# Will this change to a Trainium2 kernel pass its check?

The kernel runs 3 model parts in a row (beit, qwen317, starcoder3) on the 8 cores of one Trainium2 chip. It is written with Tile and Bass and kept as a source tree under src/, which a build step joins into one file. The check builds it, runs it in the instruction-level simulator with the race detector on, and compares the outputs with a reference. The source before the change passes.

## The change

~~~diff
--- a/src/beit/attention.py
+++ b/src/beit/attention.py
@@ -26,7 +26,7 @@
     return k.t.bp[:, u // 2 % 2, u % 2, :]
 def turn(k, n, u, e):
     k.nc.tensor.wait_ge(k.s.sp, u + 1)
-    flip(k, n, probs(k, u), 5)
+    flip(k, n, probs(k, u), range(5))
     (by_act if e else by_dve)(k, k.t.bpts[:, e, :], narrow16(k, n)[:, :640], (k.s.pn, n + 1), k.s.fn[n % 4])
 def mix(k, n, n0):
     nc, s, t = k.nc, k.s, k.t
--- a/src/beit/mlp.py
+++ b/src/beit/mlp.py
@@ -42,7 +42,7 @@
     nc.scalar.wait_ge(s.pn, n + 1)
     nc.scalar.activation(k.t.bhr[:, i % 2, :], narrow(k, n), AF.Gelu_apprx_tanh).then_inc(s.fn[n % 4], 1)
 def turn(k, at, i, made, copy=by_dve):
-    project.turn(k, at.n, k.t.bhr[:, i % 2, :], 4, k.t.bhidt[:, i % 2, :], (k.s.fn[made % 4], made // 4 + 1), copy)
+    project.turn(k, at.n, k.t.bhr[:, i % 2, :], range(4), k.t.bhidt[:, i % 2, :], (k.s.fn[made % 4], made // 4 + 1), copy)
     return at._replace(n=at.n + 1)
 def down(k, at, m, i, turned, sent, halves=(0, 1)):
     t = k.t
--- a/src/beit/qkv.py
+++ b/src/beit/qkv.py
@@ -72,7 +72,7 @@
 def turn_heads(k, m, n, made):
     nc, s, t = k.nc, k.s, k.t
     nc.tensor.wait_ge(s.fn[made % 4], made // 4 + 1)
-    flip(k, n, t.bqkv[:, m, :256], 2)
+    flip(k, n, t.bqkv[:, m, :256], range(2))
     nc.scalar.wait_ge(s.pn, n + 1)
     for e in range(2):
         rows = slice(64 * e, 64 * e + 64)
--- a/src/common/matmul.py
+++ b/src/common/matmul.py
@@ -9,12 +9,12 @@
 def accumulate_begin(k, out, left, right, n):
     for j in range(n):
         k.nc.tensor.matmul(out, left(j), right(j), start=j == 0, stop=False)
-def flip(k, n, rows, count):
+def flip(k, n, rows, blocks):
     nc, s = k.nc, k.s
     bank = narrow16(k, n)
     nc.tensor.wait_ge(s.fn[n % 4], n // 4)
-    for i in range(count):
-        last = nc.tensor.transpose(bank[:, i * 128:i * 128 + 128], rows[:, i * 128:i * 128 + 128], k.t.ident[:])
+    for i, b in enumerate(blocks):
+        last = nc.tensor.transpose(bank[:, i * 128:i * 128 + 128], rows[:, b * 128:b * 128 + 128], k.t.ident[:])
     last.then_inc(s.pn, 1)
 def fold(k, n, parts, chunks):
     nc, s = k.nc, k.s
--- a/src/common/project.py
+++ b/src/common/project.py
@@ -1,17 +1,22 @@
 from src.common.arena import narrow16, wide
 from src.common.evac import by_act, by_dve
-from src.common.matmul import accumulate, flip
-def turn(k, n, rows, count, out, ready, copy=by_dve):
+from src.common.matmul import accumulate, accumulate_begin, flip
+def turn(k, n, rows, blocks, out, ready, copy=by_dve):
     k.nc.tensor.wait_ge(*ready)
-    flip(k, n, rows, count)
-    copy(k, out, narrow16(k, n)[:, :128 * count], (k.s.pn, n + 1), k.s.fn[n % 4])
-def down(k, w, left, right, n, out, after=(), halves=(0, 1)):
+    flip(k, n, rows, blocks)
+    copy(k, out[:, 128 * blocks[0]:128 * blocks[-1] + 128], narrow16(k, n)[:, :128 * len(blocks)], (k.s.pn, n + 1), k.s.fn[n % 4])
+def down(k, w, left, right, n, out, after=(), halves=(0, 1), early=0, between=None):
     nc, s = k.nc, k.s
+    part = lambda h: slice(512 * h, 512 * h + 512)
+    if 0 in halves:
+        nc.tensor.wait_ge(s.fw[w % 2], 2 * (w // 2))
+    if early:
+        for h in halves:
+            accumulate_begin(k, wide(k, w)[:, part(h)], left, lambda c: right(c, part(h)), early)
+        between()
     for h in halves:
-        if h == 0:
-            nc.tensor.wait_ge(s.fw[w % 2], 2 * (w // 2))
-        cols = slice(512 * h, 512 * h + 512)
-        accumulate(k, wide(k, w)[:, cols], left, lambda c: right(c, cols), n).then_inc(s.pw, 1)
+        cols = part(h)
+        accumulate(k, wide(k, w)[:, cols], left, lambda c: right(c, cols), n, first=early).then_inc(s.pw, 1)
         for gate in after:
             (nc.scalar if h else nc.vector).wait_ge(*gate)
         (by_act if h else by_dve)(k, out[:, cols], wide(k, w)[:, cols], (s.pw, 2 * w + 1 + h), s.fw[w % 2])
--- a/src/common/rows.py
+++ b/src/common/rows.py
@@ -1,14 +1,14 @@
-from src.common.arena import narrow
+from src.common.arena import narrow16
 def rows(k, at, y, out, ready, copies):
     nc, s = k.nc, k.s
     _, t, c = y.shape
     nc.tensor.wait_ge(*ready)
-    for i in range(c // 4):
-        n, h, half = at.n + i, i // 2, i % 2
+    for h in range(c // 8):
+        n = at.n + h
         nc.tensor.wait_ge(s.fn[n % 4], n // 4)
         for j in range(8):
-            last = nc.tensor.matmul(narrow(k, n)[:t, j::8], y[:, :, h * 8 + j], k.t.ident[:, 64 * half:64 * half + 64], start=True, stop=True)
+            last = nc.tensor.transpose(narrow16(k, n)[:t, j::8], y[:, :, h * 8 + j], k.t.ident[:])
         last.then_inc(s.pn, 1)
-        copies[i % 2](k, out[:, i * 512:i * 512 + 512], narrow(k, n)[:t, :], (s.pn, n + 1), s.fn[n % 4])
-    return at._replace(n=at.n + c // 4)
+        copies[h % 2](k, out[:, h * 1024:h * 1024 + 1024], narrow16(k, n)[:t, :], (s.pn, n + 1), s.fn[n % 4])
+    return at._replace(n=at.n + c // 8)
 
--- a/src/common/stream.py
+++ b/src/common/stream.py
@@ -18,7 +18,8 @@
 def by_features(dst, w, h):
     rows = w.rearrange("(h p j) n -> h j p n", p=128, j=8)
     return [(dst[:, j, :], rows[h, j]) for j in range(8)]
-def by_rows(dst, w, block):
-    rows, cols = w.rearrange("(c p) n -> c p n", p=128), slice(1024 * block, 1024 * block + 1024)
-    return [(dst[:, c, cols], rows[c, :, cols]) for c in range(rows.shape[0])]
+def by_rows(dst, w, block, to=None):
+    part = lambda b: slice(1024 * b, 1024 * b + 1024)
+    rows = w.rearrange("(c p) n -> c p n", p=128)
+    return [(dst[:, c, part(block if to is None else to)], rows[c, :, part(block)]) for c in range(rows.shape[0])]
 
--- a/src/order/qwen.py
+++ b/src/order/qwen.py
@@ -53,38 +53,44 @@
     at = b_mlp.down(k, at, 2, 4, turned2, 33)
     return at, done, at.w - 1
 def mlp(k, at, attention_done, beit_down):
-    nc, s, t = k.nc, k.s, k.t
+    nc, s = k.nc, k.s
     nc.sync.wait_ge(*attention_done)
     stream.issue(k, qwen.loads(k, 4, (s.got[13], 16)))
     stream.issue(k, star.loads(k, 0, ()))
     stream.issue(k, star.loads(k, 1, ((s.got[15], 16),)))
+    step, turned = [at], []
+    def turn(m, made):
+        def stage():
+            turned.append(step[0].n)
+            step[0] = q_mlp.turn(k, step[0], m, made, 0)
+        return stage
     w = at.w
     for i in range(2):
         for h in range(2):
-            q_mlp.block(k, w + i, w, 0, i, h, 13)
+            q_mlp.block(k, w + i, w, 0, i, h, 13, turn(0, w + 1) if i and h else None)
             if (i, h) == (0, 0):
-                at = q_tok.enter_sum(k, at, 1, 11)
+                step[0] = q_tok.enter_sum(k, step[0], 1, 11)
             if (i, h) == (0, 1):
                 norm.table(k)
-                at = q_tok.enter_finish(k, at, 1, 14)
-    at = q_mlp.down(k, at._replace(w=w + 2), 0, w + 1, 10)
+                step[0] = q_tok.enter_finish(k, step[0], 1, 14)
+    at = q_mlp.down(k, step[0]._replace(w=w + 2), 0, w + 1, turned[0], 10)
     q_attn.send(k, 15, 0, (at.w - 2, at.w - 1))
     nc.gpsimd.wait_ge(s.got[15], 16)
     b_mlp.send(k, 12, REST, [beit_down])
     w = at.w
     for h in range(2):
         q_mlp.block(k, w, w, 1, 0, h, 14)
-    q_mlp.block(k, w + 1, w, 1, 1, 0, 14)
+    stream.issue(k, star.loads(k, 2, ((s.pw, 2 * w + 2),)), 5)
+    stream.issue(k, star.loads(k, 3, ((s.pw, 2 * w + 4),)), 5)
     norm.table(k)
     n = at.n
-    at = s_tok.arrive_sum(k, q_tok.leave(k, at, 0, 15), 0, n)
-    step = [at]
+    step[0] = s_tok.arrive_sum(k, q_tok.leave(k, at, 0, 15), 0, n)
     def center():
         step[0] = s_tok.arrive_center(k, step[0], 0)
-    q_mlp.block(k, w + 1, w, 1, 1, 1, 14, center)
-    at = s_tok.arrive_finish(k, step[0]._replace(w=w + 2), 0, 17)
-    stream.issue(k, star.loads(k, 2, ((s.pw, 2 * at.w), (s.got[17], 16))))
-    at = q_mlp.down(k, at, 1, w + 1, 11)
+    q_mlp.block(k, w + 1, w, 1, 1, 0, 14, center)
+    step[0] = s_tok.arrive_finish(k, step[0], 0, 17)
+    q_mlp.block(k, w + 1, w, 1, 1, 1, 14, turn(1, w + 1))
+    at = q_mlp.down(k, step[0]._replace(w=w + 2), 1, w + 1, turned[1], 11)
     nc.gpsimd.wait_ge(s.sent[12], 16)
     q_attn.send(k, 16, 1, (at.w - 2, at.w - 1))
     nc.gpsimd.wait_ge(s.pw, 2 * at.w)
--- a/src/order/star.py
+++ b/src/order/star.py
@@ -8,43 +8,57 @@
 from src.starcoder3 import mlp as s_mlp, tokens as s_tok
 def mlp(k, at):
     nc, s, t = k.nc, k.s, k.t
+    step, turned = [at], []
+    def turn(m, made):
+        def stage():
+            turned.append(step[0].n)
+            step[0] = s_mlp.turn(k, step[0], m, made, 0)
+        return stage
+    def rest(m, made, more=lambda at: at):
+        def stage():
+            n = step[0].n
+            step[0] = more(s_mlp.turn(k, step[0], m, made, 1))
+            nc.tensor.wait_ge(s.fn[n % 4], n // 4 + 1)
+        return stage
+    def arrive(at):
+        n = at.n
+        return s_tok.arrive_sum(k, q_tok.leave(k, at, 1, 16), 1, n)
     w = at.w
-    for h in range(2):
-        s_mlp.block(k, w, 0, h, 17)
-    turned = at.n
-    at = s_mlp.turn(k, at._replace(w=w + 1), 0, w)
+    s_mlp.block(k, w, 0, 0, 17)
+    s_mlp.block(k, w, 0, 1, 17, turn(0, w))
     norm.table(k)
-    n = at.n
-    at = s_tok.arrive_sum(k, q_tok.leave(k, at, 1, 16), 1, n)
-    y1_done = (s.fn[n % 4], n // 4 + 1)
     for eng in (nc.scalar, nc.vector):
         for x in (15, 16):
             eng.wait_ge(s.sent[x], 16)
     nc.gpsimd.wait_ge(s.credit[1], 16)
+    y1_done = (s.fn[(step[0].n + 1) % 4], (step[0].n + 1) // 4 + 1)
+    at = s_mlp.down(k, step[0]._replace(w=w + 1), 0, 0, turned[0], 21, between=rest(0, w, arrive))
+    at = step[0]._replace(w=at.w)
+    at = s_mlp.down(k, at, 0, 1, turned[0], 22, (0,))
     at = s_tok.arrive_center(k, at, 1)
-    at = s_mlp.down(k, at, 0, 0, turned, 21)
+    at = s_mlp.down(k, at, 0, 1, turned[0], 22, (1,))
+    at = s_mlp.down(k, at, 0, 2, turned[0], 23, (0,))
     at = s_tok.arrive_finish(k, at, 1, 18)
-    for i in (1, 2):
-        at = s_mlp.down(k, at, 0, i, turned, 21 + i)
+    at = s_mlp.down(k, at, 0, 2, turned[0], 23, (1,))
     at = b_mlp.leave(k, at, (12,), REST, 0)
     at = rows(k, at, t.by[:], t.brows[:], (s.nd, at.dve), (by_act, by_dve))
-    y0 = (at.n - 2, at.n - 1)
-    at = rows(k, at, t.qy[:], t.qrows[:32, :2048], y1_done, (by_act, by_dve))
-    for n in (at.n - 4, at.n - 3):
-        nc.scalar.wait_ge(s.fn[n % 4], n // 4 + 1)
+    at = rows(k, at, t.qy[:], t.qrows[:32, :2048], y1_done, (by_dve, by_act))
+    n = at.n - 2
+    nc.scalar.wait_ge(s.fn[n % 4], n // 4 + 1)
     nc.scalar.copy(t.qrows[:32, 2048:], t.qrows[:32, :1024]).then_inc(s.res2, 1)
-    for n in (*y0, *range(at.n - 4, at.n)):
+    for n in range(at.n - 3, at.n):
         nc.gpsimd.wait_ge(s.fn[n % 4], n // 4 + 1)
     first.send(k, [((), 19, first.rows_of(k.y[0]), t.brows[:]), ((), 20, first.rows_of(k.y[1]), t.qrows[:32, :2048])])
     w = at.w
-    for h in range(2):
-        s_mlp.block(k, w, 1, h, 18)
+    step[0] = at
+    s_mlp.block(k, w, 1, 0, 18)
+    s_mlp.block(k, w, 1, 1, 18, turn(1, w))
     landed(k, nc.tensor, "sbias")
     nc.tensor.wait_ge(s.res2, 1)
-    turned = at.n
-    at = s_mlp.turn(k, at._replace(w=w + 1), 1, w)
-    for i in range(3):
-        at = s_mlp.down(k, at, 1, i, turned, 24 + i)
+    at = s_mlp.down(k, step[0]._replace(w=w + 1), 1, 0, turned[1], 24, between=rest(1, w))
+    at = step[0]._replace(w=at.w)
+    for i in (1, 2):
+        at = s_mlp.down(k, at, 1, i, turned[1], 24 + i)
     pieces = []
     for m in range(2):
         for i in range(3):
--- a/src/qwen317/mlp.py
+++ b/src/qwen317/mlp.py
@@ -24,14 +24,22 @@
         nc.vector.wait_ge(s.fw[w_gate % 2], 2 * (w_gate // 2) + 2)
         nc.vector.wait_ge(s.pw, 2 * w + 1 + h)
         nc.vector.tensor_tensor(t.qhr[:, m, cols], t.qact[:, m, cols], bank, op=OP.mult).then_inc(s.fw[w % 2], 1)
-def down(k, at, m, made, sent):
-    nc, s, t, n = k.nc, k.s, k.t, at.n
-    project.turn(k, n, t.qhr[:, m, :], 6, t.qhidt[:, m, :], (s.fw[made % 2], 2 * (made // 2) + 2))
-    nc.tensor.wait_ge(s.fn[n % 4], n // 4 + 1)
+def turn(k, at, m, made, piece):
+    project.turn(k, at.n, k.t.qhr[:, m, :], (range(4), range(4, 6))[piece], k.t.qhidt[:, m, :], (k.s.fw[made % 2], 2 * (made // 2) + 1 + piece))
+    return at._replace(n=at.n + 1)
+def down(k, at, m, made, turned, sent):
+    nc, s, t = k.nc, k.s, k.t
+    step = [at]
+    def rest():
+        n = step[0].n
+        step[0] = turn(k, step[0], m, made, 1)
+        nc.tensor.wait_ge(s.fn[n % 4], n // 4 + 1)
+    nc.tensor.wait_ge(s.fn[turned % 4], turned // 4 + 1)
     for i in range(2):
         base = 1024 * i
         landed(k, nc.tensor, f"qdown{i}")
         project.down(k, at.w + i, lambda c: t.qhidt[:, m, c * 128:c * 128 + 128],
-                     lambda c, cols: t.qdown_w[:, c, base + cols.start:base + cols.stop], 6, part(k, m)[:, base:base + 1024], ((s.sent[sent], 16),))
-    return at._replace(n=n + 1, w=at.w + 2)
+                     lambda c, cols: t.qdown_w[:, c, base + cols.start:base + cols.stop], 6, part(k, m)[:, base:base + 1024], ((s.sent[sent], 16),),
+                     early=4 * (i == 0), between=rest)
+    return step[0]._replace(w=at.w + 2)
 
--- a/src/qwen317/qkv.py
+++ b/src/qwen317/qkv.py
@@ -38,7 +38,7 @@
 def turn(k, at, m):
     n = at.n
     k.nc.tensor.wait_ge(k.s.rd, 3 * m + 3)
-    flip(k, n, k.t.qrot[:, m, :], 3)
+    flip(k, n, k.t.qrot[:, m, :], range(3))
     by_dve(k, k.t.qkt[:, :, m * 128:m * 128 + 128], narrow16(k, n)[:, :384].rearrange("p (h q) -> p h q", h=3), (k.s.pn, n + 1), k.s.fn[n % 4])
     return at._replace(n=n + 1)
 
--- a/src/starcoder3/mlp.py
+++ b/src/starcoder3/mlp.py
@@ -1,11 +1,11 @@
 from src.common import exchange, project
 from src.common.arena import wide
-from src.common.matmul import accumulate
+from src.common.matmul import accumulate, accumulate_begin
 from src.common.stream import landed
 from src.common.types import AF
 from src.starcoder3.config import CHUNKS
 from src.starcoder3.plan import up_weight
-def block(k, w, m, h, x):
+def block(k, w, m, h, x, between=None):
     nc, s, t = k.nc, k.s, k.t
     a, b = (0, 512, 768)[h:h + 2]
     bank, cols = wide(k, w)[:, a:b], slice(a, b)
@@ -13,21 +13,27 @@
         nc.tensor.wait_ge(s.got[x], 16)
         landed(k, nc.tensor, "sup0", "sup1")
         nc.tensor.wait_ge(s.fw[w % 2], 2 * (w // 2))
-    accumulate(k, bank, lambda j: (t.shall0, t.shall1)[m][:, :, j], lambda j: up_weight(k, j, cols), CHUNKS, t.srow[:, cols]).then_inc(s.pw, 1)
+    left, right, first = lambda j: (t.shall0, t.shall1)[m][:, :, j], lambda j: up_weight(k, j, cols), 0
+    if between is not None:
+        first = CHUNKS // 2
+        accumulate_begin(k, bank, left, right, first)
+        between()
+    accumulate(k, bank, left, right, CHUNKS, t.srow[:, cols], first).then_inc(s.pw, 1)
     nc.scalar.wait_ge(s.pw, 2 * w + 1 + h)
     nc.scalar.activation(t.shr[:, m, cols], bank, AF.Gelu_apprx_tanh).then_inc(s.fw[w % 2], 1)
-def turn(k, at, m, made):
-    project.turn(k, at.n, k.t.shr[:, m, :], 6, k.t.shidt[:, m, :], (k.s.fw[made % 2], 2 * (made // 2) + 2))
+def turn(k, at, m, made, piece):
+    project.turn(k, at.n, k.t.shr[:, m, :], (range(4), range(4, 6))[piece], k.t.shidt[:, m, :], (k.s.fw[made % 2], 2 * (made // 2) + 1 + piece))
     return at._replace(n=at.n + 1)
-def down(k, at, m, i, turned, x):
+def down(k, at, m, i, turned, x, halves=(0, 1), between=None):
     nc, s, t, w = k.nc, k.s, k.t, at.w
-    landed(k, nc.tensor, f"sdown{i}")
-    nc.tensor.wait_ge(s.fn[turned % 4], turned // 4 + 1)
-    base = 1024 * i
-    project.down(k, w, lambda c: t.shidt[:, m, c * 128:c * 128 + 128],
-                 lambda c, cols: t.sdown_w[:, c, base + cols.start:base + cols.stop], 6, t.spart[:, m, base:base + 1024])
-    nc.gpsimd.wait_ge(s.fw[w % 2], 2 * (w // 2) + 2)
-    piece = slice(1024 * i, 1024 * i + 1024)
-    exchange.scatter(k, x, t.sgot[:, m:m + 1, piece], t.spart[:, m:m + 1, piece])
-    return at._replace(w=w + 1)
+    weight, piece = getattr(t, f"sdown{i}_w"), slice(1024 * i, 1024 * i + 1024)
+    if 0 in halves:
+        landed(k, nc.tensor, f"sdown{i}")
+        nc.tensor.wait_ge(s.fn[turned % 4], turned // 4 + 1)
+    project.down(k, w, lambda c: t.shidt[:, m, c * 128:c * 128 + 128], lambda c, cols: weight[:, c, cols], 6,
+                 t.spart[:, m, piece], halves=halves, early=4 * (between is not None), between=between)
+    if 1 in halves:
+        nc.gpsimd.wait_ge(s.fw[w % 2], 2 * (w // 2) + 2)
+        exchange.scatter(k, x, t.sgot[:, m:m + 1, piece], t.spart[:, m:m + 1, piece])
+    return at._replace(w=w + (1 in halves))
 
--- a/src/starcoder3/plan.py
+++ b/src/starcoder3/plan.py
@@ -8,7 +8,7 @@
     *stack(17_664, 0, 9, ("pick", [33, 32], BF)),
     *stack(Q, 4, 7, ("sup0_w", [128, 16, 768], BF)),
     *stack(arena.BEIT_W + 12_288, 5, 7, ("sup1_w", [128, 8, 768], BF)),
-    *stack(Q + 24_576, 6, 7, ("sdown_w", [128, 6, 3072], BF)),
+    *stack(Q + 24_576, 6, 7, *((f"sdown{i}_w", [128, 6, 1024], BF) for i in range(3))),
     *stack(A + 10_240, 5, 6, ("shall0", [128, 128, 24], BF)),
     *stack(A + 24_576, 5, 7, ("shall1", [128, 128, 24], BF)),
     *stack(A + 37_376, 5, 7, ("sx", [128, 32, 24], F32), ("shs", [128, 32, 24], BF)),
@@ -29,8 +29,8 @@
         yield "sup1", by_features(t.sup1_w, up, 2), None
         yield "sbias", [(t.qrows[32:33, :], k.ins["starcoder3_b_down"][:].unsqueeze(0))], None
     else:
-        for i in range(3):
-            yield f"sdown{i}", by_rows(t.sdown_w, k.ins["starcoder3_w_down"], i), None
+        for i in ((0, 1), (2,))[part - 2]:
+            yield f"sdown{i}", by_rows(getattr(t, f"sdown{i}_w"), k.ins["starcoder3_w_down"], i, 0), None
 def up_weight(k, j, cols):
     return k.t.sup0_w[:, j, cols] if j < 16 else k.t.sup1_w[:, j - 16, cols]
 
~~~

## Review

The diff splits sdown_w into three tiles in src/starcoder3/plan.py and moves their loads earlier, dropping the wait on s.got[17]. This look asks where the three tiles lie, what shares their place, and which loads are issued in which part.

~~~text
$ cat -n src/starcoder3/plan.py | sed -n '1,45p'
1	from src.common import arena
2	from src.common.arena import stack
3	from src.common.stream import by_features, by_rows
4	from src.common.types import BF, F32
5	A, Q = arena.ACTS, arena.QWEN_W
6	ROWS = [
7	    *stack(14_848, 0, 9, ("srow", [1, 768], BF)),
8	    *stack(17_664, 0, 9, ("pick", [33, 32], BF)),
9	    *stack(Q, 4, 7, ("sup0_w", [128, 16, 768], BF)),
10	    *stack(arena.BEIT_W + 12_288, 5, 7, ("sup1_w", [128, 8, 768], BF)),
11	    *stack(Q + 24_576, 6, 7, ("sdown_w", [128, 6, 3072], BF)),
12	    *stack(A + 10_240, 5, 6, ("shall0", [128, 128, 24], BF)),
13	    *stack(A + 24_576, 5, 7, ("shall1", [128, 128, 24], BF)),
14	    *stack(A + 37_376, 5, 7, ("sx", [128, 32, 24], F32), ("shs", [128, 32, 24], BF)),
15	    *stack(Q + 86_016, 6, 7, ("shr", [128, 2, 768], BF)),
16	    *stack(A, 7, 7, ("spart", [128, 2, 3072], BF), ("shidt", [128, 2, 768], BF)),
17	    *stack(A + 42_752, 7, 7, ("srows", [16, 6, 1024], BF)),
18	    *stack(Q + 73_728, 7, 7, ("sgot", [128, 2, 3072], BF)),
19	    *stack(arena.BEIT_W, 7, 7, *((f"sout{i}", [128, 1024], BF) for i in range(6))),
20	]
21	UNDER_OUT = ("qact", "qhr", "qhidt", "bqkv_w", "bo_w", "bup_w", "bdown_w", "sup1_w")
22	def loads(k, part, gates):
23	    up, t = k.ins["starcoder3_w_up"], k.t
24	    for gate in gates:
25	        k.nc.sync.wait_ge(*gate)
26	    if part == 0:
27	        yield "sup0", [d for h in range(2) for d in by_features(t.sup0_w[:, 8 * h:8 * h + 8, :], up, h)], None
28	    elif part == 1:
29	        yield "sup1", by_features(t.sup1_w, up, 2), None
30	        yield "sbias", [(t.qrows[32:33, :], k.ins["starcoder3_b_down"][:].unsqueeze(0))], None
31	    else:
32	        for i in range(3):
33	            yield f"sdown{i}", by_rows(t.sdown_w, k.ins["starcoder3_w_down"], i), None
34	def up_weight(k, j, cols):
35	    return k.t.sup0_w[:, j, cols] if j < 16 else k.t.sup1_w[:, j - 16, cols]
~~~

sup0_w takes Q to Q+24_576 and the three sdown tiles take 12_288 bytes each from Q+24_576 to Q+61_440, the old range; shr starts at Q+86_016. shidt lies in phase 7, while turn now writes it earlier. Following arena.stack and arena.QWEN_W from this file: how do phases and bases work, and how are banks mapped?

~~~text
$ cat -n src/common/arena.py | sed -n '1,70p'
1	from types import SimpleNamespace
2	from src.common.types import BF, F32
3	SBUF = 212_640
4	FIXED, BEIT_W, ACTS, QWEN_W = 0, 18_432, 43_008, 113_664
5	def stack(offset, born, dies, *items):
6	    rows = []
7	    for name, shape, dtype in items:
8	        size = 4 if dtype is F32 else 2
9	        for d in shape[1:]:
10	            size *= d
11	        rows.append((name, shape, dtype, offset, -(-size // 32) * 32, born, dies))
12	        offset += -(-size // 32) * 32
13	    return rows
14	def check(rows):
15	    for i, (name, _, _, at, size, born, dies) in enumerate(rows):
16	        assert at + size <= SBUF, (name, at + size)
17	        for other, _, _, at2, size2, born2, dies2 in rows[:i]:
18	            assert name != other and (at + size <= at2 or at2 + size2 <= at or dies < born2 or dies2 < born), (name, other)
19	def place(nc, base, rows):
20	    check(rows)
21	    return SimpleNamespace(**{name: nc.alloc_sbuf_tensor_at(name, shape, dtype, offset=base + at) for name, shape, dtype, at, *_ in rows})
22	def wide(k, w):
23	    return k.psum[:, w % 2 * 1024:w % 2 * 1024 + 1024]
24	def narrow(k, n):
25	    b = 4 + n % 4
26	    return k.psum[:, b * 512:b * 512 + 512]
27	def narrow16(k, n):
28	    return narrow(k, n).bitcast(BF)
~~~

The same plan file gives sdown and shidt their offsets relative to Q and A. Which other tiles are placed relative to the Qwen weight region, at what offsets and phases, over the whole of src/?

~~~text
$ grep -rnE 'stack\(|QWEN_W|PHASE|phase' src
src/starcoder3/plan.py:5:A, Q = arena.ACTS, arena.QWEN_W
src/starcoder3/plan.py:7:    *stack(14_848, 0, 9, ("srow", [1, 768], BF)),
src/starcoder3/plan.py:8:    *stack(17_664, 0, 9, ("pick", [33, 32], BF)),
src/starcoder3/plan.py:9:    *stack(Q, 4, 7, ("sup0_w", [128, 16, 768], BF)),
src/starcoder3/plan.py:10:    *stack(arena.BEIT_W + 12_288, 5, 7, ("sup1_w", [128, 8, 768], BF)),
src/starcoder3/plan.py:11:    *stack(Q + 24_576, 6, 7, ("sdown_w", [128, 6, 3072], BF)),
src/starcoder3/plan.py:12:    *stack(A + 10_240, 5, 6, ("shall0", [128, 128, 24], BF)),
src/starcoder3/plan.py:13:    *stack(A + 24_576, 5, 7, ("shall1", [128, 128, 24], BF)),
src/starcoder3/plan.py:14:    *stack(A + 37_376, 5, 7, ("sx", [128, 32, 24], F32), ("shs", [128, 32, 24], BF)),
src/starcoder3/plan.py:15:    *stack(Q + 86_016, 6, 7, ("shr", [128, 2, 768], BF)),
src/starcoder3/plan.py:16:    *stack(A, 7, 7, ("spart", [128, 2, 3072], BF), ("shidt", [128, 2, 768], BF)),
src/starcoder3/plan.py:17:    *stack(A + 42_752, 7, 7, ("srows", [16, 6, 1024], BF)),
src/starcoder3/plan.py:18:    *stack(Q + 73_728, 7, 7, ("sgot", [128, 2, 3072], BF)),
src/starcoder3/plan.py:19:    *stack(arena.BEIT_W, 7, 7, *((f"sout{i}", [128, 1024], BF) for i in range(6))),
src/qwen317/plan.py:9:    *stack(4_160, 0, 9, ("qvec", [128, 80], BF), ("qvecf", [128, 80], F32), ("qms", [128, 2, 3], F32), ("qy", [128, 32, 16], BF)),
src/qwen317/plan.py:10:    *stack(arena.QWEN_W, 0, 3, ("qqkv_w", [128, 16, 512], BF), ("qo_w", [128, 2, 2048], BF)),
src/qwen317/plan.py:11:    *stack(arena.QWEN_W + 24_576, 0, 5, ("qgu_w", [128, 2, 16, 768], BF)),
src/qwen317/plan.py:12:    *stack(arena.QWEN_W + 73_728, 4, 5, ("qdown_w", [128, 6, 2048], BF)),
src/qwen317/plan.py:13:    *stack(arena.QWEN_W + 73_728, 2, 3, ("qn", [128, 2, 3, 128], F32), ("qsw", [128, 2, 3, 128], F32), ("qrot", [128, 2, 384], BF),
src/qwen317/plan.py:16:    *stack(arena.QWEN_W + 93_184, 0, 3, ("qgs", [128, 2, 2, 128], F32)),
src/qwen317/plan.py:17:    *stack(A + 62_720, 0, 3, ("qcg", [128, 2, 3, 128], F32), ("qsg", [128, 2, 3, 128], F32), ("qcs", [128, 2, 2, 64], BF), ("qg", [128, 2, 128], BF)),
src/qwen317/plan.py:18:    *stack(A + 62_720, 5, 9, ("qrows", [33, 3072], BF)),
src/qwen317/plan.py:19:    *stack(6_144, 2, 3, ("qz", [128, 256, 8], BF)),
src/qwen317/plan.py:20:    *stack(A + 42_752, 4, 5, ("qhall", [128, 256, 16], BF)),
src/qwen317/plan.py:21:    *stack(A + 50_944, 2, 5, ("qhs", [128, 32, 16], BF), ("qzs", [128, 32, 8], BF)),
src/qwen317/plan.py:22:    *stack(A + 52_480, 2, 6, ("qx", [128, 32, 16], F32)),
src/qwen317/plan.py:23:    *stack(A + 16_384, 3, 6, ("qgot", [128, 2, 2048], BF)),
src/qwen317/plan.py:24:    *stack(A + 30_720, 3, 6, ("qpart0", [128, 2048], BF)),
src/qwen317/plan.py:25:    *stack(A + 6_144, 3, 6, ("qpart1", [128, 2048], BF)),
src/qwen317/plan.py:26:    *stack(arena.BEIT_W, 5, 5, ("qact", [128, 2, 768], F32), ("qhr", [128, 2, 768], BF), ("qhidt", [128, 2, 768], BF)),
src/common/arena.py:4:FIXED, BEIT_W, ACTS, QWEN_W = 0, 18_432, 43_008, 113_664
src/common/arena.py:5:def stack(offset, born, dies, *items):
src/common/consts.py:3:ROWS = stack(
src/common/consts.py:6:) + stack(13_824, 0, 9, ("zeros", [128, 512], BF))
src/beit/plan.py:8:    *stack(1_920, 0, 9, ("bvec", [128, 64], BF), ("bvecf", [128, 64], F32), ("lsbo", [128, 8], F32), ("lsbd", [128, 8], F32),
src/beit/plan.py:11:    *stack(arena.BEIT_W, 0, 1, ("bqkv_w", [128, 3, 8, 128], BF), ("bo_w", [128, 1024], BF)),
src/beit/plan.py:12:    *stack(arena.BEIT_W + 8_192, 0, 4, ("bup_w", [128, 8, 512], BF), ("bdown_w", [128, 4, 1024], BF)),
src/beit/plan.py:13:    *stack(arena.ACTS, 0, 0, ("bx", [128, 5, 1024], BF), ("bh0", [128, 8, 640], BF), ("bxn", [128, 2, 1024], BF)),
src/beit/plan.py:14:    *stack(arena.ACTS, 1, 2, ("bgot_r", [128, 3, 1024], BF)),
src/beit/plan.py:15:    *stack(6_144, 4, 7, ("blate", [128, 3, 1024], BF)),
(55 lines in all)
~~~

The qgu_w line of that list gives it as Q+24_576 to Q+73_728, two slices of 24_576 bytes, so sdown0_w and sdown1_w would cover slice 0 and sdown2_w half of slice 1. The list shows 40 of its 55 lines. From the calls stream.issue(..., 5) and by_rows in the diff: which engine and semaphore carries a load, and what does the 5 mean?

~~~text
$ cat -n src/common/stream.py | sed -n '1,30p'
1	from src.common.sems import LOADS
2	def issue(k, loads, depth=LOADS):
3	    nc, ring = k.nc, k.s.ld
4	    for name, dmas, gate in loads:
5	        if gate is not None:
6	            nc.sync.wait_ge(*gate)
7	        for dst, src in dmas:
8	            i = k.dmas
9	            if i >= depth:
10	                nc.sync.wait_ge(ring[(i - depth) % LOADS], 16 * ((i - depth) // LOADS + 1))
11	            nc.sync.dma_start(dst, src).then_inc(ring[i % LOADS], 16)
12	            k.dmas = i + 1
13	        k.load[name] = (k.dmas - min(len(dmas), LOADS), k.dmas)
14	def landed(k, eng, *names):
15	    for name in names:
16	        for i in range(*k.load[name]):
17	            eng.wait_ge(k.s.ld[i % LOADS], 16 * (i // LOADS + 1))
18	def by_features(dst, w, h):
19	    rows = w.rearrange("(h p j) n -> h j p n", p=128, j=8)
20	    return [(dst[:, j, :], rows[h, j]) for j in range(8)]
21	def by_rows(dst, w, block):
22	    rows, cols = w.rearrange("(c p) n -> c p n", p=128), slice(1024 * block, 1024 * block + 1024)
23	    return [(dst[:, c, cols], rows[c, :, cols]) for c in range(rows.shape[0])]
~~~

The diff gates each sdown load on s.pw counts, where old code added s.got[17]. Around the hunk in src/qwen317/mlp.py: which slice of qgu_w does each block read, and who increments s.pw and s.fw?

~~~text
$ cat -n src/qwen317/mlp.py | sed -n '1,40p'
1	from src.common import project
2	from src.common.arena import wide
3	from src.common.matmul import accumulate, accumulate_begin
4	from src.common.stream import landed
5	from src.common.types import AF, OP
6	from src.qwen317.plan import part
7	def block(k, w, w_gate, m, i, h, x, between=None):
8	    nc, s, t = k.nc, k.s, k.t
9	    a, b = (0, 512, 768)[h:h + 2]
10	    bank, cols = wide(k, w)[:, a:b], slice(a, b)
11	    if h == 0:
12	        nc.tensor.wait_ge(s.got[x], 16)
13	        landed(k, nc.tensor, *(("qwgate0", "qwgate1"), ("qwup0", "qwup1"))[i])
14	        nc.tensor.wait_ge(s.fw[w % 2], 2 * (w // 2))
15	    left, right = lambda j: t.qhall[:, m * 128:m * 128 + 128, j], lambda j: t.qgu_w[:, i, j, cols]
16	    if between is not None:
17	        accumulate_begin(k, bank, left, right, 8)
18	        between()
19	    accumulate(k, bank, left, right, 16, first=8 * (between is not None)).then_inc(s.pw, 1)
20	    if i == 0:
21	        nc.scalar.wait_ge(s.pw, 2 * w + 1 + h)
22	        nc.scalar.activation(t.qact[:, m, cols], bank, AF.Silu).then_inc(s.fw[w % 2], 1)
23	    else:
24	        nc.vector.wait_ge(s.fw[w_gate % 2], 2 * (w_gate // 2) + 2)
25	        nc.vector.wait_ge(s.pw, 2 * w + 1 + h)
26	        nc.vector.tensor_tensor(t.qhr[:, m, cols], t.qact[:, m, cols], bank, op=OP.mult).then_inc(s.fw[w % 2], 1)
27	def down(k, at, m, made, sent):
28	    nc, s, t, n = k.nc, k.s, k.t, at.n
29	    project.turn(k, n, t.qhr[:, m, :], 6, t.qhidt[:, m, :], (s.fw[made % 2], 2 * (made // 2) + 2))
30	    nc.tensor.wait_ge(s.fn[n % 4], n // 4 + 1)
31	    for i in range(2):
32	        base = 1024 * i
33	        landed(k, nc.tensor, f"qdown{i}")
34	        project.down(k, at.w + i, lambda c: t.qhidt[:, m, c * 128:c * 128 + 128],
35	                     lambda c, cols: t.qdown_w[:, c, base + cols.start:base + cols.stop], 6, part(k, m)[:, base:base + 1024], ((s.sent[sent], 16),))
36	    return at._replace(n=n + 1, w=at.w + 2)
~~~

Continuing from the hunk in src/order/qwen.py: what stands before mlp, and which steps share the sync queue with the sdown loads?

~~~text
$ cat -n src/order/qwen.py | sed -n '1,80p'
1	from src.beit import mlp as b_mlp
2	from src.beit.config import REST
3	from src.common import exchange, norm, stream
4	from src.common.warm import warm
5	from src.qwen317 import attention as q_attn, mlp as q_mlp, plan as qwen, qkv as q_qkv, tokens as q_tok
6	from src.starcoder3 import plan as star, tokens as s_tok
7	def attention(k, at, turned0, turned4):
8	    nc, s = k.nc, k.s
9	    u = at.soft
10	    at = q_qkv.product(k, at, 0, 8)
11	    at = q_qkv.rotate(k, at, 0)
12	    at = b_mlp.down(k, at, 0, 2, turned0, 2, (0,))
13	    b_mlp.table(k)
14	    one = at.n
15	    at = b_mlp.up(k, at, 1, 4)
16	    b_mlp.activate(k, 3, one, turned4)
17	    norm.table(k)
18	    n = at.n
19	    at = q_qkv.turn(k, at, 0)
20	    at = b_mlp.down(k, at, 0, 2, turned0, 2, (1,))
21	    at = q_attn.score(k, at, 0, n)
22	    at = q_qkv.product(k, at, 1, 9)
23	    n = at.n
24	    at = q_attn.turn(k, at, 0, u)
25	    turned1 = at.n
26	    at = b_mlp.turn(k, at, 3, one)
27	    at = q_attn.mix(k, at, 0, n)
28	    n = at.n - 1
29	    at = q_qkv.rotate(k, at, 1)
30	    for eng in (nc.scalar, nc.vector):
31	        for x in (5, 6):
32	            eng.wait_ge(s.sent[x], 16)
33	    at = q_attn.project(k, at, 0, n, 10)
34	    at = b_mlp.down(k, at, 1, 3, turned1, 2, (0,))
35	    n = at.n
36	    at = q_qkv.turn(k, at, 1)
37	    at = b_mlp.down(k, at, 1, 3, turned1, 2, (1,))
38	    at = q_attn.score(k, at, 1, n)
39	    b_mlp.table(k)
40	    two = at.n
41	    at = b_mlp.up(k, at, 2, 34)
42	    b_mlp.activate(k, 4, two, turned0)
43	    norm.table(k)
44	    n = at.n
45	    at = q_attn.turn(k, at, 1, u + 2)
46	    turned2 = at.n
47	    at = b_mlp.turn(k, at, 4, two)
48	    at = q_attn.mix(k, at, 1, n)
49	    n = at.n - 1
50	    at = q_tok.enter_sum(k, at, 0, 10)
51	    at = q_attn.project(k, at, 1, n, 11, lambda at: q_tok.enter_finish(k, at, 0, 13))
52	    done = (s.pw, 2 * at.w)
53	    at = b_mlp.down(k, at, 2, 4, turned2, 33)
54	    return at, done, at.w - 1
55	def mlp(k, at, attention_done, beit_down):
56	    nc, s, t = k.nc, k.s, k.t
57	    nc.sync.wait_ge(*attention_done)
58	    stream.issue(k, qwen.loads(k, 4, (s.got[13], 16)))
59	    stream.issue(k, star.loads(k, 0, ()))
60	    stream.issue(k, star.loads(k, 1, ((s.got[15], 16),)))
61	    w = at.w
62	    for i in range(2):
63	        for h in range(2):
64	            q_mlp.block(k, w + i, w, 0, i, h, 13)
65	            if (i, h) == (0, 0):
66	                at = q_tok.enter_sum(k, at, 1, 11)
67	            if (i, h) == (0, 1):
68	                norm.table(k)
69	                at = q_tok.enter_finish(k, at, 1, 14)
70	    at = q_mlp.down(k, at._replace(w=w + 2), 0, w + 1, 10)
71	    q_attn.send(k, 15, 0, (at.w - 2, at.w - 1))
72	    nc.gpsimd.wait_ge(s.got[15], 16)
73	    b_mlp.send(k, 12, REST, [beit_down])
74	    w = at.w
75	    for h in range(2):
76	        q_mlp.block(k, w, w, 1, 0, h, 14)
77	    q_mlp.block(k, w + 1, w, 1, 1, 0, 14)
78	    norm.table(k)
79	    n = at.n
80	    at = s_tok.arrive_sum(k, q_tok.leave(k, at, 0, 15), 0, n)
~~~

The stream lines show the 5 is the depth: load i waits for load i-5 on its ring semaphore and not for load i-LOADS. The first load of star part 2 may then reuse a semaphore. Open: this count, the lost s.got[17], early shidt and qhidt writes, rows. What is LOADS, and does other code pass a depth?

~~~text
$ grep -rnE 'LOADS|stream\.issue|[^_]issue\(|\bld\b|k\.dmas|dmas =' src
src/common/stream.py:1:from src.common.sems import LOADS
src/common/stream.py:2:def issue(k, loads, depth=LOADS):
src/common/stream.py:3:    nc, ring = k.nc, k.s.ld
src/common/stream.py:8:            i = k.dmas
src/common/stream.py:10:                nc.sync.wait_ge(ring[(i - depth) % LOADS], 16 * ((i - depth) // LOADS + 1))
src/common/stream.py:11:            nc.sync.dma_start(dst, src).then_inc(ring[i % LOADS], 16)
src/common/stream.py:12:            k.dmas = i + 1
src/common/stream.py:13:        k.load[name] = (k.dmas - min(len(dmas), LOADS), k.dmas)
src/common/stream.py:17:            eng.wait_ge(k.s.ld[i % LOADS], 16 * (i // LOADS + 1))
src/common/sems.py:2:LOADS = 10
src/common/sems.py:10:        ld=many("ld", LOADS),
src/order/qwen.py:58:    stream.issue(k, qwen.loads(k, 4, (s.got[13], 16)))
src/order/qwen.py:59:    stream.issue(k, star.loads(k, 0, ()))
src/order/qwen.py:60:    stream.issue(k, star.loads(k, 1, ((s.got[15], 16),)))
src/order/qwen.py:86:    stream.issue(k, star.loads(k, 2, ((s.pw, 2 * at.w), (s.got[17], 16))))
src/order/start.py:7:    stream.issue(k, beit.loads(k, 0))
src/order/start.py:22:    stream.issue(k, beit.loads(k, 1))
src/order/start.py:23:    stream.issue(k, qwen.loads(k, 0))
src/order/start.py:24:    stream.issue(k, beit.mlp_loads(k))
src/order/start.py:25:    stream.issue(k, qwen.loads(k, 1), 4)
src/order/start.py:26:    stream.issue(k, qwen.loads(k, 2, (s.got[33], 16)), 5)
src/order/start.py:27:    stream.issue(k, qwen.loads(k, 3, (s.got[9], 16)), 6)
~~~

LOADS is 10; start.py lines 25 to 27 already use depths 4, 5, 6. A heavier hazard: shall0 (A+10_240 to A+16_384) contains shidt (A+12_288 to A+15_360), and turn(0, w) now runs inside the block that reads shall0. What writes and reads shall0 and shidt over src/?

~~~text
$ grep -rnE 'shall[01]|shidt|spart|def by_dve|def by_act|s_mlp\.|CHUNKS' src
src/starcoder3/tokens.py:23:    exchange.gather(k, x, spread((t.shall0, t.shall1)[m][:]), t.shs[:, own, :].rearrange("p (m t) c -> p m (t c)", t=16))
src/starcoder3/config.py:2:CHUNKS = WIDTH // 128
src/starcoder3/mlp.py:6:from src.starcoder3.config import CHUNKS
src/starcoder3/mlp.py:16:    accumulate(k, bank, lambda j: (t.shall0, t.shall1)[m][:, :, j], lambda j: up_weight(k, j, cols), CHUNKS, t.srow[:, cols]).then_inc(s.pw, 1)
src/starcoder3/mlp.py:20:    project.turn(k, at.n, k.t.shr[:, m, :], 6, k.t.shidt[:, m, :], (k.s.fw[made % 2], 2 * (made // 2) + 2))
src/starcoder3/mlp.py:27:    project.down(k, w, lambda c: t.shidt[:, m, c * 128:c * 128 + 128],
src/starcoder3/mlp.py:28:                 lambda c, cols: t.sdown_w[:, c, base + cols.start:base + cols.stop], 6, t.spart[:, m, base:base + 1024])
src/starcoder3/mlp.py:31:    exchange.scatter(k, x, t.sgot[:, m:m + 1, piece], t.spart[:, m:m + 1, piece])
src/starcoder3/plan.py:12:    *stack(A + 10_240, 5, 6, ("shall0", [128, 128, 24], BF)),
src/starcoder3/plan.py:13:    *stack(A + 24_576, 5, 7, ("shall1", [128, 128, 24], BF)),
src/starcoder3/plan.py:16:    *stack(A, 7, 7, ("spart", [128, 2, 3072], BF), ("shidt", [128, 2, 768], BF)),
src/common/gains.py:2:def by_act(k, w, g, chunks, some):
src/common/evac.py:1:def by_act(k, out, bank, full, free):
src/common/evac.py:4:def by_dve(k, out, bank, full, free):
src/order/star.py:13:        s_mlp.block(k, w, 0, h, 17)
src/order/star.py:15:    at = s_mlp.turn(k, at._replace(w=w + 1), 0, w)
src/order/star.py:25:    at = s_mlp.down(k, at, 0, 0, turned, 21)
src/order/star.py:28:        at = s_mlp.down(k, at, 0, i, turned, 21 + i)
src/order/star.py:41:        s_mlp.block(k, w, 1, h, 18)
src/order/star.py:45:    at = s_mlp.turn(k, at._replace(w=w + 1), 1, w)
src/order/star.py:47:        at = s_mlp.down(k, at, 1, i, turned, 24 + i)
~~~

The same hazard turns on what the copy of project.turn waits for. From the import of by_dve in the project.py hunk, this look asks which engine writes the output and which semaphores gate it before the write.

~~~text
$ cat -n src/common/evac.py | sed -n '1,30p'
1	def by_act(k, out, bank, full, free):
2	    k.nc.scalar.wait_ge(*full)
3	    k.nc.scalar.copy(out, bank).then_inc(free, 1)
4	def by_dve(k, out, bank, full, free):
5	    k.nc.vector.wait_ge(*full)
6	    k.nc.vector.tensor_copy(out, bank).then_inc(free, 1)
~~~

The depth change and the shall0 overlap both depend on how the simulator judges order. This look asks what the docs say about the race detector and whether loads on one queue complete in order.

~~~text
$ grep -rnE '[Rr]ace|stale|in order|uninitiali|unwritten|FIFO' docs
(library or docs, not printed)
~~~

evac.py lines 4 to 6 gate the vector copy by pn alone, so shidt can be written while block (0, 1) still reads shall0. The docs list did not settle queue order or detector terms. From the matmul.py hunk: where does accumulate resume with first, and what waits or increments lie between?

~~~text
$ cat -n src/common/matmul.py | sed -n '1,35p'
1	from src.common.arena import narrow, narrow16
2	def accumulate(k, out, left, right, n, row=None, first=0):
3	    nc = k.nc
4	    for j in range(first, n):
5	        last = nc.tensor.matmul(out, left(j), right(j), start=j == 0, stop=j == n - 1 and row is None)
6	    if row is not None:
7	        last = nc.tensor.matmul(out, k.t.one[:], row, start=False, stop=True)
8	    return last
9	def accumulate_begin(k, out, left, right, n):
10	    for j in range(n):
11	        k.nc.tensor.matmul(out, left(j), right(j), start=j == 0, stop=False)
12	def flip(k, n, rows, count):
13	    nc, s = k.nc, k.s
14	    bank = narrow16(k, n)
15	    nc.tensor.wait_ge(s.fn[n % 4], n // 4)
16	    for i in range(count):
17	        last = nc.tensor.transpose(bank[:, i * 128:i * 128 + 128], rows[:, i * 128:i * 128 + 128], k.t.ident[:])
18	    last.then_inc(s.pn, 1)
19	def fold(k, n, parts, chunks):
20	    nc, s = k.nc, k.s
21	    sums = narrow(k, n)[:, :16 * len(parts) * chunks].rearrange("p (t c) -> p t c", c=chunks)
22	    nc.tensor.wait_ge(s.fn[n % 4], n // 4)
23	    for i, part in enumerate(parts):
24	        for c in range(chunks):
25	            h, j = divmod(c, 8)
26	            last = nc.tensor.matmul(sums[:, 16 * i:16 * i + 16, c], part[:, h * 1024 + j:h * 1024 + 1024:8], k.t.sel[:], start=True, stop=True)
27	    last.then_inc(s.pn, 1)
28	    return sums
~~~

Still open are the depth change from 10 to 5 and how the simulator names the shall0 overlap. This look asks where lib/ defines its race detection.

~~~text
$ grep -rnE '([Rr]ace (detect|condition)|detect_race|RaceDetect|stale read|uninitialized (read|memory))' lib/concourse
(library or docs, not printed)
~~~

The diff of src/starcoder3/mlp.py calls accumulate for the remaining chunks straight after between(), and matmul.py lines 2 to 11 add no wait. The lib/ list did not settle queue order. Does the check report the overlap of shall0 and shidt?

## Verdict

1. The change calls s_mlp.turn(0) inside s_mlp.block(w, 0, 1), after accumulate_begin of half of CHUNKS. Before, src/order/star.py line 15 called it after both blocks.
2. plan.py lines 12 and 16: shall0 takes A+10_240 to A+16_384 (128*24*2 = 6_144 bytes), phases 5-6. spart takes 2*3072*2 = 12_288 bytes from A, so shidt takes A+12_288 to A+15_360 in phase 7, inside shall0. arena.check compares the declared phases and cannot see the earlier write.
3. Before, project.turn waited for fw+2, the evacuation of both halves, hence after the last read of shall0. Now piece 0 waits for fw+1, the first half. The vector copy (evac.py lines 4-6) waits for pn of the transposes, then writes 1_024 bytes from A+12_288. The tensor engine goes on reading shall0[:, :, j] for the other chunks; nothing orders the two. This hazard likely fires.
4. sdown0_w and sdown1_w cover qgu_w slice 0, sdown2_w half of slice 1; the gates pw 2w+2 and 2w+4 follow their last reads for m=1. Closed.
5. Depth 5 after LOADS = 10 leaves some earlier loads of a ring semaphore unawaited. start.py lines 25-27 also pass small depths, but queue completion order was not read. Open, weighed lower.
6. The packing in rows, the y1_done count and the waits inside leave and arrive were not followed. Open, weighed lower.
The likely result is a data race at the shidt write.

Forecast: data race.

## The check

~~~text
tile_stack_beit_qwen317_starcoder3.py: 40 modules, 1460 lines
E   concourse.bass_interp.WorkerRaceCondition: Worker process crashed during simulation: 1 (exit code 1), 2 (exit code 1), 3 (exit code 1), 4 (exit code 1), 5 (exit code 1), 6 (exit code 1), 7 (exit code 1), 8 (exit code 1)
E   Worker 1 raised bass_rust.RaceCondition: Single-core race (core 0)
E   WRITE(timed_kernel/shidt_193) without proper synchronization with prior op READ(timed_kernel/shall0_187) which is PE instruction #815, but this WRITE is only synchronized with PE instructions through #814.
E   Prior Instruction I-2565 :  PE Matmult out=[dt.float32@psum_set+1536:[[4096, 128], [1, 256]]] in=[dt.bfloat16@timed_kernel/sup0_w_182_set+9728:[[12288, 128], [1, 256]], dt.bfloat16@timed_kernel/shall0_187_set+12:[[3072, 128], [24, 128]]] start_tensor_calc=False stop_tensor_calc=False tile_size=(128, 128) tile_position=(0, 0)  layer=timed_kernel
E   Current Instruction I-2564 : DVE TensorCopy wait:S[pn]>=93 out=[dt.bfloat16@timed_kernel/shidt_193_set:[[1536, 128], [1, 512]]] in=[dt.bfloat16@psum_set+4096:[[8192, 128], [1, 512]]]  update:S[fn0]++1 layer=timed_kernel
E   Prior READ AP: PhysicalAccessPattern(ap=[[3072, 128], [24, 128]], offset=12, dtype=dt.bfloat16, dynamic_ap_info=None, memref='timed_kernel/shall0_187', memsetref='timed_kernel/shall0_187_set', shape_register=None, bass_ap=None)
E   Current WRITE AP: PhysicalAccessPattern(ap=[[1536, 128], [1, 512]], offset=0, dtype=dt.bfloat16, dynamic_ap_info=None, memref='timed_kernel/shidt_193', memsetref='timed_kernel/shidt_193_set', shape_register=None, bass_ap=None)
E   Shadow view of prior READ:1311
E   Shadow view of current WRITE:1346
E   Prior Instruction Traceback:
E     File "test_sim_stack_beit_qwen317_starcoder3.py", line 1161, in test_tile_stack_beit_qwen317_starcoder3
E       _rtest()
E     File "test_sim_stack_beit_qwen317_starcoder3.py", line 867, in test_tile_stack_beit_qwen317_starcoder3
E       _ret = tile_stack_beit_qwen317_starcoder3_kernel(tc, ins, outs)
E     File "src/main.py:14, in tile_stack_beit_qwen317_starcoder3_kernel
E       schedule__run(tc, ins, outs)
E     File "src/schedule.py:25, in schedule__run
E       order_star__mlp(k, at)
E     File "src/order/star.py:28, in order_star__mlp
E       starcoder3_mlp__block(k, w, 0, 1, 17, turn(0, w))
E     File "src/starcoder3/mlp.py:21, in starcoder3_mlp__block
E       common_matmul__accumulate(k, bank, left, right, starcoder3_config__CHUNKS, t.srow[:, cols], first).then_inc(s.pw, 1)
E     File "src/common/matmul.py:5, in common_matmul__accumulate
E       last = nc.tensor.matmul(out, left(j), right(j), start=j == 0, stop=j == n - 1 and row is None)
E   Current Instruction Traceback:
E     File "test_sim_stack_beit_qwen317_starcoder3.py", line 1161, in test_tile_stack_beit_qwen317_starcoder3
E       _rtest()
E     File "test_sim_stack_beit_qwen317_starcoder3.py", line 867, in test_tile_stack_beit_qwen317_starcoder3
E       _ret = tile_stack_beit_qwen317_starcoder3_kernel(tc, ins, outs)
E     File "src/main.py:14, in tile_stack_beit_qwen317_starcoder3_kernel
E       schedule__run(tc, ins, outs)
E     File "src/schedule.py:25, in schedule__run
E       order_star__mlp(k, at)
E     File "src/order/star.py:28, in order_star__mlp
E       starcoder3_mlp__block(k, w, 0, 1, 17, turn(0, w))
E     File "src/starcoder3/mlp.py:20, in starcoder3_mlp__block
E       between()
E     File "src/order/star.py:15, in stage
E       step[0] = starcoder3_mlp__turn(k, step[0], m, made, 0)
E     File "src/starcoder3/mlp.py:25, in starcoder3_mlp__turn
...
E     File "src/common/evac.py:6, in common_evac__by_dve
E       k.nc.vector.tensor_copy(out, bank).then_inc(free, 1)
E   caused by RuntimeError: in instruction I-2564: OpDebugInfo(OpDebugInfoData { op_name: None, tensorizer_id: None, filename: Some("tile_stack_beit_qwen317_starcoder3.py"), lineno: Some(215), bass_funcname: Some("common_evac__by_dve"), kernel_name: Some("test_tile_stack_beit_qwen317_starcoder3:timed_kernel"), 
E   (The other workers' errors are in this exception's `raised`, and on stderr.)
1 failed
~~~

## Finding the cause

The run reported the race of shidt against shall0: DVE copy I-2564 writes while PE read I-2565 of block (0, 1) is unordered. A cure can move shidt away from shall0. This look asks which Qwen tiles use bytes from QWEN_W+61_440 to QWEN_W+73_728, between sdown2_w and sgot, and in which phases.

~~~text
$ cat -n src/qwen317/plan.py | sed -n '1,45p'
1	from src.common import arena
2	from src.common.arena import stack
3	from src.common.stream import by_features, by_rows
4	from src.common.types import BF, F32
5	VECTORS = ("qwen317_g_a", "qwen317_g_m", "starcoder3_g_m", "starcoder3_b_m")
6	STARTS = (0, 16, 32, 56, 80)
7	A = arena.ACTS
8	ROWS = [
9	    *stack(4_160, 0, 9, ("qvec", [128, 80], BF), ("qvecf", [128, 80], F32), ("qms", [128, 2, 3], F32), ("qy", [128, 32, 16], BF)),
10	    *stack(arena.QWEN_W, 0, 3, ("qqkv_w", [128, 16, 512], BF), ("qo_w", [128, 2, 2048], BF)),
11	    *stack(arena.QWEN_W + 24_576, 0, 5, ("qgu_w", [128, 2, 16, 768], BF)),
12	    *stack(arena.QWEN_W + 73_728, 4, 5, ("qdown_w", [128, 6, 2048], BF)),
13	    *stack(arena.QWEN_W + 73_728, 2, 3, ("qn", [128, 2, 3, 128], F32), ("qsw", [128, 2, 3, 128], F32), ("qrot", [128, 2, 384], BF),
14	           ("qjunk", [128, 2, 3, 128], BF), ("qv", [128, 2, 3, 128], F32), ("qkt", [128, 3, 256], BF), ("qval", [128, 2, 128], BF),
15	           ("qp", [128, 4, 256], BF), ("qpts", [128, 2, 512], BF), ("qmix", [128, 2, 256], BF)),
16	    *stack(arena.QWEN_W + 93_184, 0, 3, ("qgs", [128, 2, 2, 128], F32)),
17	    *stack(A + 62_720, 0, 3, ("qcg", [128, 2, 3, 128], F32), ("qsg", [128, 2, 3, 128], F32), ("qcs", [128, 2, 2, 64], BF), ("qg", [128, 2, 128], BF)),
18	    *stack(A + 62_720, 5, 9, ("qrows", [33, 3072], BF)),
19	    *stack(6_144, 2, 3, ("qz", [128, 256, 8], BF)),
20	    *stack(A + 42_752, 4, 5, ("qhall", [128, 256, 16], BF)),
21	    *stack(A + 50_944, 2, 5, ("qhs", [128, 32, 16], BF), ("qzs", [128, 32, 8], BF)),
22	    *stack(A + 52_480, 2, 6, ("qx", [128, 32, 16], F32)),
23	    *stack(A + 16_384, 3, 6, ("qgot", [128, 2, 2048], BF)),
24	    *stack(A + 30_720, 3, 6, ("qpart0", [128, 2048], BF)),
25	    *stack(A + 6_144, 3, 6, ("qpart1", [128, 2048], BF)),
26	    *stack(arena.BEIT_W, 5, 5, ("qact", [128, 2, 768], F32), ("qhr", [128, 2, 768], BF), ("qhidt", [128, 2, 768], BF)),
27	]
28	def loads(k, part, gate=None):
29	    ins, t = k.ins, k.t
30	    half = lambda i, n, h: by_features(t.qgu_w[:, i, 8 * h:8 * h + 8, :], ins[f"qwen317_w_{n}"], h)
31	    if part == 0:
32	        for n, a, b in (("q", 0, 256), ("k", 256, 384), ("v", 384, 512)):
33	            w = ins[f"qwen317_w_{n}"].rearrange("(h p j) n -> h p j n", p=128, j=8)
34	            yield f"qw{n}", [(t.qqkv_w[:, 8 * h:8 * h + 8, a:b], w[h]) for h in range(2)], gate
35	    elif part == 1:
36	        yield "qo_w", by_rows(t.qo_w, ins["qwen317_w_o"], 0) + by_rows(t.qo_w, ins["qwen317_w_o"], 1), gate
37	        yield "qwgate0", half(0, "gate", 0), gate
38	    elif part == 2:
39	        yield "qwgate1", half(0, "gate", 1), gate
40	    elif part == 3:
41	        for h in range(2):
42	            yield f"qwup{h}", half(1, "up", h), gate
43	    else:
44	        for i in range(2):
45	            yield f"qdown{i}", by_rows(t.qdown_w, ins["qwen317_w_down"], i), gate
~~~

The earlier list over src/ was cut at 40 lines: does any Beit tile lie at or above 113_664 in phases 6 or 7?

~~~text
$ cat -n src/beit/plan.py | sed -n '1,45p'
1	from concourse import bass
2	from src.common import arena
3	from src.common.arena import stack
4	from src.common.stream import by_features, by_rows
5	from src.common.types import BF, F32
6	VECTORS = ("g_a", "b_a", "b_o", "ls_a", "g_m", "b_m", "b_down", "ls_m")
7	ROWS = [
8	    *stack(1_920, 0, 9, ("bvec", [128, 64], BF), ("bvecf", [128, 64], F32), ("lsbo", [128, 8], F32), ("lsbd", [128, 8], F32),
9	           ("mx", [128, 4], F32), ("rs", [128, 4], F32), ("nsum", [128, 64], F32), ("nrstd", [128, 64], F32),
10	           ("bst", [128, 2, 2, 6], F32), ("bmv", [128, 5, 2], F32), ("brs", [128, 5], F32), ("brow", [1, 512], BF)),
11	    *stack(arena.BEIT_W, 0, 1, ("bqkv_w", [128, 3, 8, 128], BF), ("bo_w", [128, 1024], BF)),
12	    *stack(arena.BEIT_W + 8_192, 0, 4, ("bup_w", [128, 8, 512], BF), ("bdown_w", [128, 4, 1024], BF)),
13	    *stack(arena.ACTS, 0, 0, ("bx", [128, 5, 1024], BF), ("bh0", [128, 8, 640], BF), ("bxn", [128, 2, 1024], BF)),
14	    *stack(arena.ACTS, 1, 2, ("bgot_r", [128, 3, 1024], BF)),
15	    *stack(6_144, 4, 7, ("blate", [128, 3, 1024], BF)),
16	    *stack(arena.ACTS + 6_144, 1, 2, ("bgot_l", [128, 2, 1024], BF)),
17	    *stack(arena.ACTS + 10_240, 1, 4, ("bhall_r", [128, 384, 8], BF)),
18	    *stack(arena.ACTS + 16_384, 1, 2, ("bhall_l", [128, 256, 8], BF)),
19	    *stack(arena.ACTS + 20_480, 1, 1, ("bpts", [128, 2, 640], BF), ("bmix", [128, 128], BF)),
20	    *stack(arena.ACTS + 24_576, 0, 4, ("bpart_r", [128, 3, 1024], BF)),
21	    *stack(arena.ACTS + 30_720, 0, 2, ("bpart_l", [128, 2, 1024], BF)),
22	    *stack(arena.ACTS + 34_816, 0, 7, ("bxt", [128, 80, 8], F32)),
23	    *stack(arena.ACTS + 37_376, 0, 4, ("bhs", [128, 80, 8], BF)),
24	    *stack(arena.ACTS + 38_656, 0, 1, ("bqkv", [128, 5, 384], BF), ("bqkt", [128, 3, 640], BF), ("bpos", [128, 2, 1152], BF), ("bp", [128, 2, 2, 640], BF)),
25	    *stack(arena.ACTS + 38_656, 2, 4, ("bhr", [128, 2, 512], BF), ("bhidt", [128, 2, 512], BF)),
26	    *stack(arena.ACTS + 56_064, 0, 0, ("bxr", [80, 1024], BF), ("bbias", [1, 384], BF)),
27	    *stack(12_288, 0, 0, ("bbrow", [1, 384], BF)),
28	    *stack(arena.ACTS + 56_064, 1, 7, ("nx", [128, 512], F32), ("nsq", [128, 512], F32)),
29	    *stack(16_384, 2, 9, ("by", [128, 80, 8], BF)),
30	    *stack(arena.ACTS + 60_160, 5, 9, ("brows", [80, 1024], BF)),
31	]
32	def loads(k, part):
33	    ins, t = k.ins, k.t
34	    x = lambda m: (f"bx{m}", [(t.bx[:, m, :], ins["beit_x"][m * 128:m * 128 + 128, :])], None)
35	    if part == 0:
36	        for m in range(2):
37	            yield x(m)
38	        for i, n in enumerate("qkv"):
39	            yield f"bw{n}", [(t.bqkv_w[:, i], ins[f"beit_w_{n}"].rearrange("(p j) n -> p j n", j=8))], None
40	        for m in range(2, 5):
41	            yield x(m)
42	        return
43	    rows = [ins["beit_pos_bias"][e:e + 1, 0:1152] for e in range(2)]
44	    yield "bpos", [(t.bpos[:, e, :], bass.AP(row.tensor, row.offset, [[1, 128], [1, 1152]])) for e, row in enumerate(rows)], None
45	    yield "bo_w", [(t.bo_w[:], ins["beit_w_o"][:, :])], None
~~~

The message names src/order/star.py lines 15 and 28 in the changed tree. This look asks which steps follow there, so that each later write and read of shidt and spart can be set against the phases.

~~~text
$ cat -n src/order/star.py | sed -n '1,80p'
1	from src.beit import mlp as b_mlp
2	from src.beit.config import REST
3	from src.common import first, norm
4	from src.common.evac import by_act, by_dve
5	from src.common.rows import rows
6	from src.common.stream import landed
7	from src.qwen317 import tokens as q_tok
8	from src.starcoder3 import mlp as s_mlp, tokens as s_tok
9	def mlp(k, at):
10	    nc, s, t = k.nc, k.s, k.t
11	    step, turned = [at], []
12	    def turn(m, made):
13	        def stage():
14	            turned.append(step[0].n)
15	            step[0] = s_mlp.turn(k, step[0], m, made, 0)
16	        return stage
17	    def rest(m, made, more=lambda at: at):
18	        def stage():
19	            n = step[0].n
20	            step[0] = more(s_mlp.turn(k, step[0], m, made, 1))
21	            nc.tensor.wait_ge(s.fn[n % 4], n // 4 + 1)
22	        return stage
23	    def arrive(at):
24	        n = at.n
25	        return s_tok.arrive_sum(k, q_tok.leave(k, at, 1, 16), 1, n)
26	    w = at.w
27	    s_mlp.block(k, w, 0, 0, 17)
28	    s_mlp.block(k, w, 0, 1, 17, turn(0, w))
29	    norm.table(k)
30	    for eng in (nc.scalar, nc.vector):
31	        for x in (15, 16):
32	            eng.wait_ge(s.sent[x], 16)
33	    nc.gpsimd.wait_ge(s.credit[1], 16)
34	    y1_done = (s.fn[(step[0].n + 1) % 4], (step[0].n + 1) // 4 + 1)
35	    at = s_mlp.down(k, step[0]._replace(w=w + 1), 0, 0, turned[0], 21, between=rest(0, w, arrive))
36	    at = step[0]._replace(w=at.w)
37	    at = s_mlp.down(k, at, 0, 1, turned[0], 22, (0,))
38	    at = s_tok.arrive_center(k, at, 1)
39	    at = s_mlp.down(k, at, 0, 1, turned[0], 22, (1,))
40	    at = s_mlp.down(k, at, 0, 2, turned[0], 23, (0,))
41	    at = s_tok.arrive_finish(k, at, 1, 18)
42	    at = s_mlp.down(k, at, 0, 2, turned[0], 23, (1,))
43	    at = b_mlp.leave(k, at, (12,), REST, 0)
44	    at = rows(k, at, t.by[:], t.brows[:], (s.nd, at.dve), (by_act, by_dve))
45	    at = rows(k, at, t.qy[:], t.qrows[:32, :2048], y1_done, (by_dve, by_act))
46	    n = at.n - 2
47	    nc.scalar.wait_ge(s.fn[n % 4], n // 4 + 1)
48	    nc.scalar.copy(t.qrows[:32, 2048:], t.qrows[:32, :1024]).then_inc(s.res2, 1)
49	    for n in range(at.n - 3, at.n):
50	        nc.gpsimd.wait_ge(s.fn[n % 4], n // 4 + 1)
51	    first.send(k, [((), 19, first.rows_of(k.y[0]), t.brows[:]), ((), 20, first.rows_of(k.y[1]), t.qrows[:32, :2048])])
52	    w = at.w
53	    step[0] = at
54	    s_mlp.block(k, w, 1, 0, 18)
55	    s_mlp.block(k, w, 1, 1, 18, turn(1, w))
56	    landed(k, nc.tensor, "sbias")
57	    nc.tensor.wait_ge(s.res2, 1)
58	    at = s_mlp.down(k, step[0]._replace(w=w + 1), 1, 0, turned[1], 24, between=rest(1, w))
59	    at = step[0]._replace(w=at.w)
60	    for i in (1, 2):
61	        at = s_mlp.down(k, at, 1, i, turned[1], 24 + i)
62	    pieces = []
63	    for m in range(2):
64	        for i in range(3):
65	            at, piece = s_tok.leave(k, at, m, i, 21 + 3 * m + i, 27 + 3 * m + i)
66	            pieces.append(piece)
67	    first.send(k, pieces)
~~~

The diff leaves UNDER_OUT in src/starcoder3/plan.py, a list of tile names, untouched. This look asks where it is used.

~~~text
$ grep -rnE 'UNDER_OUT|alloc_sbuf_tensor|place\(|ROWS|shidt|sdown_w' src
src/starcoder3/tokens.py:15:    return norm.ln_sum(k, at._replace(dve=at.dve + 1), t.sx[:, own, :])
src/starcoder3/tokens.py:42:    return at._replace(w=w + 1), piece
src/starcoder3/mlp.py:25:    project.turn(k, at.n, k.t.shr[:, m, :], (range(4), range(4, 6))[piece], k.t.shidt[:, m, :], (k.s.fw[made % 2], 2 * (made // 2) + 1 + piece))
src/starcoder3/mlp.py:26:    return at._replace(n=at.n + 1)
src/starcoder3/mlp.py:33:    project.down(k, w, lambda c: t.shidt[:, m, c * 128:c * 128 + 128], lambda c, cols: weight[:, c, cols], 6,
src/starcoder3/mlp.py:38:    return at._replace(w=w + (1 in halves))
src/starcoder3/plan.py:6:ROWS = [
src/starcoder3/plan.py:16:    *stack(A, 7, 7, ("spart", [128, 2, 3072], BF), ("shidt", [128, 2, 768], BF)),
src/starcoder3/plan.py:21:UNDER_OUT = ("qact", "qhr", "qhidt", "bqkv_w", "bo_w", "bup_w", "bdown_w", "sup1_w")
src/qwen317/tokens.py:20:    return at._replace(dve=at.dve + 1)
src/qwen317/tokens.py:30:    return norm.rms_sum(k, at._replace(n=n + 1), t.qx[:, own, :], own.start)
src/qwen317/tokens.py:46:    return at._replace(n=n + 1)
src/qwen317/mlp.py:29:    return at._replace(n=at.n + 1)
src/qwen317/mlp.py:44:    return step[0]._replace(w=at.w + 2)
src/qwen317/plan.py:8:ROWS = [
src/qwen317/attention.py:22:    return at._replace(n=at.n + 2, soft=at.soft + 2)
src/qwen317/attention.py:34:    return at._replace(n=n + 1)
src/qwen317/attention.py:45:    return at._replace(n=n + 1)
src/qwen317/attention.py:58:    return at._replace(w=w + 2)
src/qwen317/qkv.py:15:    return at._replace(n=n + 1)
src/qwen317/qkv.py:43:    return at._replace(n=n + 1)
src/schedule.py:12:        t = arena.place(nc, base, consts.ROWS + beit_plan.ROWS + qwen_plan.ROWS + star_plan.ROWS)
src/schedule.py:15:        done = {(k.s.end, 4): [v[:] for n, v in vars(t).items() if n[:4] != "sout" and n not in star_plan.UNDER_OUT] + [psum[:, :]]}
src/schedule.py:16:        done |= {(k.s.got[24], 16): [getattr(t, n)[:] for n in star_plan.UNDER_OUT]}
src/common/first.py:19:            g.remote_dma(place(rank), source, remote_sem=s.got[x], local_sem=s.sent[x], pid=first.pnc, routing_id=arm.pa.rid, dma_engine_mask=ENGINES)
src/common/norm.py:26:    return at._replace(dve=at.dve + 1)
src/common/norm.py:38:    return at._replace(n=n + 1, dve=q + 2)
src/common/norm.py:51:    return at._replace(n=n + 1, norm=at.norm + 1, dve=q + 3)
src/common/norm.py:60:    return at._replace(dve=q + 2)
src/common/norm.py:72:    return at._replace(n=n + 1, norm=at.norm + 1, dve=q + 1)
src/common/arena.py:19:def place(nc, base, rows):
src/common/arena.py:21:    return SimpleNamespace(**{name: nc.alloc_sbuf_tensor_at(name, shape, dtype, offset=base + at) for name, shape, dtype, at, *_ in rows})
src/common/rows.py:13:    return at._replace(n=at.n + c // 8)
src/common/consts.py:3:ROWS = stack(
src/order/qwen.py:76:    at = q_mlp.down(k, step[0]._replace(w=w + 2), 0, w + 1, turned[0], 10)
src/order/qwen.py:93:    at = q_mlp.down(k, step[0]._replace(w=w + 2), 1, w + 1, turned[1], 11)
src/order/star.py:35:    at = s_mlp.down(k, step[0]._replace(w=w + 1), 0, 0, turned[0], 21, between=rest(0, w, arrive))
src/order/star.py:36:    at = step[0]._replace(w=at.w)
src/order/star.py:58:    at = s_mlp.down(k, step[0]._replace(w=w + 1), 1, 0, turned[1], 24, between=rest(1, w))
src/order/star.py:59:    at = step[0]._replace(w=at.w)
(61 lines in all)
~~~

The plans show no Qwen or Beit tile of phase 6 or 7 from Q+61_440 to Q+73_728: qgu_w ends with phase 5, qqkv_w and qo_w with phase 3, and the Beit plan stays outside. Does the kernel pass with shidt placed there?

The message names the DVE copy I-2564, which writes shidt, against the PE matmul I-2565, which reads shall0. src/order/star.py line 28 passes turn(0, w) to block, and src/starcoder3/mlp.py line 20 runs it before accumulate on line 21 reads the remaining chunks of shall0. The copy waits for pn of the transposes alone, so those matmuls are unordered with it. In src/starcoder3/plan.py line 16, shidt follows the 12_288 bytes of spart and so lies inside shall0, which spans A+10_240 to A+16_384. The change moved the first write of shidt from phase 7 to phase 6 without moving the tile. The bytes from Q+61_440, behind sdown2_w (24_576 + 3*12_288), are free in both phases; the Qwen MLP block with m, i, h = 1, 1, 1 was the last to read qgu_w there, before these transposes on the same engine.

~~~diff
--- a/src/starcoder3/plan.py
+++ b/src/starcoder3/plan.py
@@ -13,7 +13,8 @@
     *stack(A + 24_576, 5, 7, ("shall1", [128, 128, 24], BF)),
     *stack(A + 37_376, 5, 7, ("sx", [128, 32, 24], F32), ("shs", [128, 32, 24], BF)),
     *stack(Q + 86_016, 6, 7, ("shr", [128, 2, 768], BF)),
-    *stack(A, 7, 7, ("spart", [128, 2, 3072], BF), ("shidt", [128, 2, 768], BF)),
+    *stack(Q + 61_440, 6, 7, ("shidt", [128, 2, 768], BF)),
+    *stack(A, 7, 7, ("spart", [128, 2, 3072], BF)),
     *stack(A + 42_752, 7, 7, ("srows", [16, 6, 1024], BF)),
     *stack(Q + 73_728, 7, 7, ("sgot", [128, 2, 3072], BF)),
     *stack(arena.BEIT_W, 7, 7, *((f"sout{i}", [128, 1024], BF) for i in range(6))),
~~~

The placement check likely accepts shidt at Q+61_440, and the reported race on shall0 should disappear. The kernel likely passes. The less certain parts are the depth change to 5 in the load ring and the arrival stage inside the first down product, whose waits were not all read.

~~~text
tile_stack_beit_qwen317_starcoder3.py: 40 modules, 1461 lines
E   concourse.bass_interp.WorkerFailure: Worker process crashed during simulation: 1 (exit code 1), 2 (exit code 1), 3 (exit code 1), 4 (exit code 1), 5 (exit code 1), 6 (exit code 1), 7 (exit code 1), 8 (exit code 1)
E   Worker 1 raised ValueError: I-2756: a transpose of bfloat16 elements into psum with access pattern [[8192, 80], [8, 128]] ([step in elements, count], the partitions first). The tensor engine writes 2-byte slots (a 1-byte element takes a whole slot) two at a time, as one aligned 4-byte word, so some of these elements would land at other addresses than the pattern gives. Use one run of adjacent slots, or runs of an even number of adjacent slots that each start on a 4-byte boundary.
E   caused by RuntimeError: in instruction I-2756: OpDebugInfo(OpDebugInfoData { op_name: None, tensorizer_id: None, filename: Some("tile_stack_beit_qwen317_starcoder3.py"), lineno: Some(1267), bass_funcname: Some("common_rows__rows"), kernel_name: Some("test_tile_stack_beit_qwen317_starcoder3:timed_kernel"), 
E   (The other workers' errors are in this exception's `raised`, and on stderr.)
1 failed
~~~

The kernel did not pass with shidt at Q+61_440, though the reported race no longer appears. The simulator now stops at I-2756, a bfloat16 transpose in rows whose PSUM output has a step of 8 elements. Does the kernel pass if each transpose writes 128 adjacent slots and the copy interleaves the eight runs?

The message names I-2756 in common_rows__rows: a bfloat16 transpose writes PSUM with the pattern [[8192, 80], [8, 128]]. The change to src/common/rows.py replaced a matmul into the float32 bank narrow(k, n)[:t, j::8] by nc.tensor.transpose into narrow16(k, n)[:t, j::8]. The tensor engine writes 2-byte slots in aligned pairs, so runs of one slot at a step of 8 would land at wrong addresses. A run of 128 adjacent slots starting at j * 128 starts on a 4-byte boundary. Slot j * 128 + q then holds what belongs in column q * 8 + j of the output; the evacuating copy can read the bank with q outer and j inner and still write 1_024 adjacent elements.

~~~diff
--- a/src/common/rows.py
+++ b/src/common/rows.py
@@ -7,8 +7,9 @@
         n = at.n + h
         nc.tensor.wait_ge(s.fn[n % 4], n // 4)
         for j in range(8):
-            last = nc.tensor.transpose(narrow16(k, n)[:t, j::8], y[:, :, h * 8 + j], k.t.ident[:])
+            last = nc.tensor.transpose(narrow16(k, n)[:t, j * 128:j * 128 + 128], y[:, :, h * 8 + j], k.t.ident[:])
         last.then_inc(s.pn, 1)
-        copies[h % 2](k, out[:, h * 1024:h * 1024 + 1024], narrow16(k, n)[:t, :], (s.pn, n + 1), s.fn[n % 4])
+        bank = narrow16(k, n)[:t, :].rearrange("p (j q) -> p q j", j=8)
+        copies[h % 2](k, out[:, h * 1024:h * 1024 + 1024].rearrange("p (q j) -> p q j", j=8), bank, (s.pn, n + 1), s.fn[n % 4])
     return at._replace(n=at.n + c // 8)
 
~~~

The transposes into adjacent slots should be accepted, and the copies should put the columns in the same order as before the change. The kernel likely passes. A remaining risk is a wait in src/order/star.py that no longer matches the smaller number of banks used by rows.

~~~text
tile_stack_beit_qwen317_starcoder3.py: 40 modules, 1462 lines
Relative error of output 0 in the simulator: 3.404e-03
Relative error of output 1 in the simulator: 4.942e-03
Relative error of output 2 in the simulator: 5.508e-03
1 passed
~~~

The fix was run again with one part left out at a time (lines of the changed kernel):
- src/common/rows.py:10: needed; without it: E   concourse.bass_interp.WorkerFailure: Worker process crashed during simulation: 1 (exit code 1), 2 (exit code 1), 3 (exit code 1), 4 (exit code 1), 5 (exit code 1), 6 (exit code 1), 7 (exit code 1)
- src/common/rows.py:12: needed; without it: E   AssertionError: relative error 1.410770e+00 > 2e-2 in output 0
- src/starcoder3/plan.py:16: needed; without it: E   concourse.bass_interp.WorkerRaceCondition: Worker process crashed during simulation: 1 (exit code 1), 2 (exit code 1), 3 (exit code 1), 4 (exit code 1), 5 (exit code 1), 6 (exit code 1), 7 (exit c

## Why

The change ran turn(0, w) inside block (0, 1) of src/starcoder3/mlp.py, before the remaining shall0 matmuls, while src/starcoder3/plan.py still placed shidt within shall0's bytes. The vector copy waited for pn of the transposes alone, and the check raised RaceCondition: DVE write I-2564 of shidt against PE read I-2565 of shall0. With shidt at Q+61_440 the run stopped instead at I-2756 in src/common/rows.py, a bfloat16 transpose into PSUM at a step of 8 elements; with adjacent slots and an interleaving copy it passed.

The verdict named the race; the first try forecast a likely pass with the packing in rows unfollowed, and those single-slot runs were refused.

In this kernel, writing shidt without an order after the last shall0 read failed where their bytes overlapped, and held after that read or in separate bytes.

Read before the verdict: src/starcoder3/plan.py:1-45, src/common/arena.py:1-70, src/common/stream.py:1-30, src/qwen317/mlp.py:1-40, src/order/qwen.py:1-80, src/common/evac.py:1-30, src/common/matmul.py:1-35.
